# Will this change to a Trainium2 kernel pass its check?

The kernel runs 3 model parts in a row (pe, gru, lumina) on the 8 cores of one Trainium2 chip. It is written with Tile and Bass and kept as a source tree under src/, which a build step joins into one file. The check builds it, runs it in the instruction-level simulator with the race detector on, and compares the outputs with a reference. The source before the change passes.

## The change

~~~diff
--- a/src/gru/layer.py
+++ b/src/gru/layer.py
@@ -1,6 +1,7 @@
 from src.common import tables
 from src.common.lines import Batch
-from src.gru import load, output, steps
+from src.gru import load, output, state, steps
+from src.gru.config import KC
 def prefetch(k):
     up = k.up_done
     for items, mark in ((load.input_weights(k), up[0]), (load.recurrent_weights(k), up[3]), (load.output_weights(k), up[5])):
@@ -12,9 +13,18 @@
         k.pool.after(line, mark)
     load.small(k, batch)
     return batch
-def run(k, y, small, between=()):
-    sb = k.sb
-    g = steps.run(k, y, small, between)
+class Entry:
+    def __init__(self, k, small):
+        self.k, self.g, self.small, self.spread = k, steps.Steps(), small, None
+    def chunk(self, c, mark):
+        if c == 0:
+            steps.first_state(self.k, self.g, self.small)
+        if c < KC:
+            self.spread = state.spread_input(self.k, c, mark)
+        self.last = mark
+def run(k, entry, between=()):
+    sb, g = k.sb, entry.g
+    steps.run(k, g, entry.spread, entry.last, between)
     tables.use(k, tables.ATTENTION)
     late = output.rows(k, g, 4, 2, 0, [(k.dve, g.mul_n[5])], sb.g_y1[:, 1])
     return g, late, lambda: output.rows(k, g, 0, 4, 2, [(k.act, g.sig_z[5])], sb.g_y1[:, 0])
--- a/src/gru/state.py
+++ b/src/gru/state.py
@@ -1,14 +1,12 @@
 from src.common.names import P
 from src.gru.config import EACH, FIRST_BLOCK, KC, SEQ, STEPS
 BANK_A, BANK_B = 5, 6
-def spread_input(k, y):
-    nc, sb = k.nc, k.sb
-    k.dve.after(k.dve, y[KC - 1])
-    for c in range(KC):
-        src = sb.pe_y0[:, c, SEQ * FIRST_BLOCK : SEQ * (FIRST_BLOCK + STEPS)].rearrange("p (s b) -> p s b", b=SEQ)
-        dst = sb.g_xT[:, c].rearrange("p s (two b) -> p s two b", two=2)
-        inst = nc.vector.tensor_copy(dst, src.unsqueeze(2).broadcast_to([P, STEPS, 2, SEQ]))
-    return k.dve.mark(inst)
+def spread_input(k, c, mark):
+    sb = k.sb
+    src = sb.pe_y0[:, c, SEQ * FIRST_BLOCK : SEQ * (FIRST_BLOCK + STEPS)].rearrange("p (s b) -> p s b", b=SEQ)
+    dst = sb.g_xT[:, c].rearrange("p s (two b) -> p s two b", two=2)
+    k.dve.after(k.dve, mark)
+    return k.dve.mark(k.nc.vector.tensor_copy(dst, src.unsqueeze(2).broadcast_to([P, STEPS, 2, SEQ])))
 def compact(k, g, s):
     k.dve.after(k.act, g.heads[s + 1])
     k.dve.after(k.dve, g.tails[s + 1])
--- a/src/gru/steps.py
+++ b/src/gru/steps.py
@@ -21,12 +21,14 @@
             rhs = by_gate[:, cols, EACH * j : EACH * (j + 1)]
             inst = nc.tensor.matmul(out[32 * j : 32 * j + 32, 0:n], lhsT=k.sb.k_ones[0:1, 0:32], rhs=rhs, start=False, stop=True, skip_group_check=True)
     return k.pe.mark(inst)
-def input_part(k, g, s):
-    sb, x = k.sb, k.sb.g_xT[:, :, s]
+def input_r(k, g, s):
+    sb = k.sb
     k.pe.after(k.dve, g.mul_n.get(s - 2))
-    products(k, x, sb.g_w_in, "r", sb.bank(BANKS_A[s % 2]), True, sb.g_b_in[:, :])
+    products(k, sb.g_xT[:, :, s], sb.g_w_in, "r", sb.bank(BANKS_A[s % 2]), True, sb.g_b_in[:, :])
+def input_zn(k, g, s):
+    sb = k.sb
     k.pe.after(k.act, g.sig_z.get(s - 2))
-    return products(k, x, sb.g_w_in, "z n", sb.bank(BANKS_B[s % 2]), True, sb.g_b_in[:, :])
+    return products(k, sb.g_xT[:, :, s], sb.g_w_in, "z n", sb.bank(BANKS_B[s % 2]), True, sb.g_b_in[:, :])
 def keep_xn(k, g, s, mark):
     sb = k.sb
     k.act.after(k.pe, mark)
@@ -63,30 +65,31 @@
     g.new[s] = k.dve.mark(k.nc.vector.tensor_add(sb.g_h[:, (s + 1) % 2], sb.g_n[:, :], sb.g_u[:, :]))
     k.act.after(k.dve, g.new[s])
     k.dve.after(k.dve, g.new[s])
-def run(k, y, small, between):
-    nc, sb = k.nc, k.sb
-    g = Steps()
+def first_state(k, g, small):
     small.done(k.dve)
     small.done(k.pe)
-    first = k.dve.mark(nc.vector.tensor_copy(sb.g_h[:, 0], sb.g_hb[:, :]))
-    g.turned[0], g.heads[0], g.tails[0] = state.turn(k, 0, [(k.dve, y[7])])
-    spread = state.spread_input(k, y)
+    first = k.dve.mark(k.nc.vector.tensor_copy(k.sb.g_h[:, 0], k.sb.g_hb[:, :]))
+    g.turned[0], g.heads[0], g.tails[0] = state.turn(k, 0, [])
+    k.dve.after(k.dve, first)
+def run(k, g, spread, y_last, between):
     for i in range(2):
         k.stream.wait(k.pe, f"g_w_in{i}")
     k.pe.after(k.dve, spread)
-    k.dve.after(k.dve, first)
-    keep_xn(k, g, 0, input_part(k, g, 0))
+    k.pe.after(k.dve, y_last)
+    input_r(k, g, 0)
+    keep_xn(k, g, 0, input_zn(k, g, 0))
     for i in range(8):
         k.stream.wait(k.pe, f"g_w_back{i}")
     for s in range(STEPS):
         ready = gates(k, g, s, state_part(k, g, s))
         if s + 1 < STEPS:
-            mark = input_part(k, g, s + 1)
+            mark = input_zn(k, g, s + 1)
         if s < len(between):
             between[s]()
         g.turned[s + 1], g.heads[s + 1], g.tails[s + 1] = state.turn(k, s + 1, [(k.dve, ready)])
         keep_state(k, g, s)
         if s + 1 < STEPS:
+            input_r(k, g, s + 1)
             keep_xn(k, g, s + 1, mark)
         g.compact[s] = state.compact(k, g, s)
     return g
--- a/src/lumina/attention.py
+++ b/src/lumina/attention.py
@@ -10,7 +10,7 @@
     for h in range(HEADS):
         ps = sb.bank(BANKS_MAX[h])
         for t in range(TILES):
-            inst = nc.tensor.matmul(ps[:, t * TOKENS : (t + 1) * TOKENS], lhsT=sb.l_qa[0:64, h, t * P : (t + 1) * P], rhs=sb.l_ka[0:64, h], start=True, stop=True)
+            inst = nc.tensor.matmul(ps[:, t * TOKENS : (t + 1) * TOKENS], lhsT=sb.l_qa[:, h, t * P : (t + 1) * P], rhs=sb.l_ka[:, h], start=True, stop=True)
         k.dve.after(k.pe, k.pe.mark(inst))
         maxima[h] = k.dve.mark(nc.vector.reduce_max(out=sb.l_m2[:, 2 * h : 2 * h + 2], in_=ps.rearrange("p (t n) -> p t n", t=TILES), axis=AXIS.X))
     ring = softmax.Pass(BANK_ROWS)
@@ -20,7 +20,7 @@
         ps = sb.bank(BANKS_SCORE[h])
         k.pe.after(k.act, rows[h])
         for t in range(TILES):
-            inst = nc.tensor.matmul(ps[:, t * TOKENS : (t + 1) * TOKENS], lhsT=sb.l_ka[0:65, h, t * P : (t + 1) * P], rhs=sb.l_qa[0:65, h], start=True, stop=True)
+            inst = nc.tensor.matmul(ps[:, t * TOKENS : (t + 1) * TOKENS], lhsT=sb.l_ka[:, h, t * P : (t + 1) * P], rhs=sb.l_qa[:, h], start=True, stop=True)
         k.act.after(k.pe, k.pe.mark(inst))
         probs[h] = k.act.mark(nc.scalar.activation(out=sb.l_PT[:, h].rearrange("p t n -> p (t n)"), in_=ps, func=ACT.Exp, scale=SCALE))
     for h in range(HEADS):
--- a/src/lumina/enter.py
+++ b/src/lumina/enter.py
@@ -3,7 +3,7 @@
 from src.common.names import ALU, P
 from src.lumina import load, mod
 from src.lumina.config import EPS, KC, SHIFT_A, XC
-BANK_X, BANK_N, BANKS_ANGLES = 5, 6, (0, 1)
+BANK_X, BANK_N, BANKS_ANGLES = 5, 6, (4, 7)
 def turn(k, rows, mark, bank, out, copier):
     ps = k.sb.bank_bf(bank)[:, 0 : XC * 32]
     k.pe.after(*mark)
@@ -33,15 +33,21 @@
     k.pool.after(k.dve, turn(k, sb.l_n[0:32, :], (k.dve, n), BANK_N, sb.l_nT[:, :, :], k.dve))
     k.x.gather("nall", sb.l_nall[:, :, :, :].rearrange("p r c t -> p r (c t)"), sb.l_nT[:, :, :].rearrange("p c t -> p (c t)"), (k.pool, "mod"))
     return x
-def prepare(k):
-    nc, sb = k.nc, k.sb
+def load_angles(k):
     batch = Batch(k.tc, "l_angles")
+    k.pool.after(k.pe, k.down_done)
     load.angles(k, batch)
-    nc.vector.memset(sb.l_va[:, :, :, :], 1.0)
-    ones = k.dve.mark(nc.vector.memset(sb.l_ka[64:65, :, :], 1.0))
+    return batch
+def tables(k, batch):
+    sb = k.sb
     batch.done(k.pool)
     jobs = [(sb.l_angn[:, i], out[:, :].rearrange("p (c s b) -> p s c b", s=2, b=16)) for i, out in enumerate((sb.l_cosT, sb.l_sinT))]
-    return rope.tables(k, jobs, sb.l_angx, BANKS_ANGLES), ones
+    return rope.tables(k, jobs, sb.l_angx, BANKS_ANGLES)
+def blank(k):
+    nc, sb = k.nc, k.sb
+    nc.vector.memset(sb.l_qa[64:128, :, :], 0.0)
+    nc.vector.memset(sb.l_ka[64:128, :, :], 1.0)
+    return k.dve.mark(nc.vector.memset(sb.l_va[:, :, :, :], 1.0))
 def spread(k, gains):
     nc, sb = k.nc, k.sb
     k.x.arrived(k.dve, "nall")
--- a/src/lumina/layer.py
+++ b/src/lumina/layer.py
@@ -10,18 +10,21 @@
     def __init__(self, k):
         self.k, self.mark = k, None
         self.silu = mod.condition(k)
+        self.batch, self.angles = enter.load_angles(k), None
     def part(self, first, count):
         self.mark = mod.columns(self.k, self.silu, first, count)
         if first + count == 9:
             mod.send(self.k, self.mark)
-    def calls(self):
-        return [lambda: None, lambda: None] + [lambda i=i: self.part(3 * i, 3) for i in range(3)]
-def run(k, g, late, early, y1):
+    def turn_angles(self):
+        self.angles = enter.tables(self.k, self.batch)
+    def calls(self, first):
+        return [first, self.turn_angles] + [lambda i=i: self.part(3 * i, 3) for i in range(3)]
+def run(k, g, late, early, angles, y1):
     sb = k.sb
     x = enter.norm_and_send(k, g, late)
     y1.send(k, 64, 32, sb.g_y1[0:32, 1], (k.act, late))
     y1.send(k, 0, 64, sb.g_y1[0:64, 0], (k.act, early()))
-    angles, ones = enter.prepare(k)
+    ones = enter.blank(k)
     h = enter.spread(k, mod.gains(k))
     turns, v = project.run(k, h, angles, ones)
     mixed = attention.run(k, turns, v)
--- a/src/lumina/plan.py
+++ b/src/lumina/plan.py
@@ -20,10 +20,10 @@
     ("l_nT", L0 + 1536, (P, 6, 32), BF, "l_in", "l_in"),
     ("l_nall", L0 + 2304, (P, 8, 6, 32), BF, "gru_out", "l_in"),
     ("l_xT", L1, (P, 6, 32), BF, "l_in", "l_wo"),
-    ("l_angn", L1 + 384, (P, 2, 2, 32), BF, "l_in", "l_in"),
-    ("l_angx", L0 + 5376, (P, 8, 2, 32, 2), BF, "l_in", "l_in"),
-    ("l_cosT", L1 + 640, (P, 256), BF, "l_in", "l_qkv"),
-    ("l_sinT", L1 + 1152, (P, 256), BF, "l_in", "l_qkv"),
+    ("l_angx", W0 + 84480, (P, 8, 2, 32, 2), BF, "gru", "gru"),
+    ("l_angn", W0 + 86528, (P, 2, 2, 32), BF, "gru", "gru"),
+    ("l_cosT", W0 + 86784, (P, 256), BF, "gru", "l_qkv"),
+    ("l_sinT", W0 + 87296, (P, 256), BF, "gru", "l_qkv"),
     ("l_recv", V0, (P, 8, 384), BF, "l_in", "l_down"),
     ("l_h2all", V0 + 6144, (P, 8, 12, 32), BF, "l_in", "l_ff"),
     ("l_hT", V0 + 12288, (P, 12, 256), BF, "l_in", "l_qkv"),
--- a/src/pe/attention.py
+++ b/src/pe/attention.py
@@ -63,6 +63,7 @@
         for which in range(2):
             k.pe.after(p.turns[i, which].adder, p.turns[i, which].done)
     k.pe.after(k.dve, p.values[last])
+    k.pe.after(k.pool, p.blank)
     tables.use(k, tables.ATTENTION)
     for unit in max_units(k, s, 0):
         unit()
--- a/src/pe/first.py
+++ b/src/pe/first.py
@@ -4,23 +4,22 @@
 LAST = {3: 0, 7: 1, 9: 2}
 def blank(k):
     nc, sb = k.nc, k.sb
-    nc.vector.memset(sb.pe_va[:, :, 64:192], 1.0)
-    nc.vector.memset(sb.pe_qa[64:128, :, :], 0.0)
-    m = k.dve.mark(nc.vector.memset(sb.pe_ka[64:128, :, :], 0.0))
-    k.dve.after(k.dve, m)
-    return k.dve.mark(nc.vector.memset(sb.pe_ka[64:65, :, :], 1.0))
+    k.pool.chain(nc.gpsimd.memset(sb.pe_va[:, :, 64:192], 1.0))
+    k.pool.chain(nc.gpsimd.memset(sb.pe_qa[64:128, :, :], 0.0))
+    return k.pool.chain(nc.gpsimd.memset(sb.pe_ka[64:128, :, :], 1.0))
 def run(k, loads):
     sb = k.sb
     n, p = norm.Norm(), project.Chunks()
-    blank(k)
     loads.consts.done(k.pe)
+    loads.angles.done(k.pool)
+    jobs = [(sb.pe_angn[:, i, c[0] : c[0] + c[1]], columns(out, c)) for c in CHUNKS for i, out in enumerate((sb.pe_cosT, sb.pe_sinT))]
+    tables = rope.tables(k, jobs, sb.pe_angx, (4, 5))
     norm.stats(k, n, 0, loads.x[0])
     norm.rows(k, n, 0)
     norm.stats(k, n, 1, loads.x[1])
     norm.rows(k, n, 1)
     norm.scale(k, n, 0)
     norm.turn(k, n, 0, (0, 1))
-    scaled, bias = project.fold(k, loads.qkv, loads.early)
     marks = {}
     for t in range(2, TILES + 4):
         if t < TILES:
@@ -30,9 +29,7 @@
             norm.scale(k, n, t - 1)
             norm.turn(k, n, t - 1, (0, 1))
         if t == 3:
-            loads.angles.done(k.pool)
-            jobs = [(sb.pe_angn[:, i, c[0] : c[0] + c[1]], columns(out, c)) for c in CHUNKS for i, out in enumerate((sb.pe_cosT, sb.pe_sinT))]
-            tables = rope.tables(k, jobs, sb.pe_angx, (4, 5))
+            scaled, bias = project.fold(k, loads.qkv, loads.early)
         i = LAST.get(t - 3)
         if i is not None:
             project.turn(k, p, i, CHUNKS[i], tables, k.dve if i == 2 else k.pool)
@@ -41,6 +38,6 @@
         if i is not None:
             marks[i] = project.products(k, p, i, CHUNKS[i], [(k.act, n.copied[t - 1]), (k.dve, scaled)])
             project.raw(k, p, i, CHUNKS[i][3], marks[i])
-    k.norms = n
+    k.norms, p.blank = n, blank(k)
     return p
 
--- a/src/pe/layer.py
+++ b/src/pe/layer.py
@@ -12,12 +12,12 @@
         self.x = [Batch(tc, f"x{t}") for t in range(TILES)]
 def start(k):
     loads = Loads(k)
+    load.angles(k, loads.angles)
+    consts.load(k, loads.consts)
     load.x_tiles(k, loads.x)
+    vectors.load_early(k, loads.early)
+    load.projection_weights(k, loads.qkv)
     vectors.load_late(k, loads.late)
-    consts.load(k, loads.consts)
-    load.projection_weights(k, loads.qkv)
-    vectors.load_early(k, loads.early)
-    load.angles(k, loads.angles)
     return loads
 def run(k):
     nc, sb = k.nc, k.sb
@@ -40,7 +40,6 @@
     tables.use(k, tables.GATES)
     gru_layer.prefetch(k)
     lumina_layer.prefetch_early(k)
-    small = gru_layer.small_loads(k, [(k.pe, k.wo_done)])
-    y = mlp.down(k, act, x2_mark)
-    return y, mlp.rows(k, y), small
+    entry = gru_layer.Entry(k, gru_layer.small_loads(k, [(k.pe, k.wo_done)]))
+    return mlp.down(k, act, x2_mark, entry.chunk), entry
 
--- a/src/pe/mlp.py
+++ b/src/pe/mlp.py
@@ -23,7 +23,7 @@
     bias = sb.v_bdls[:, :].unsqueeze(2).broadcast_to([P, KC, OWN])
     k.dve.after(k.dve, ready)
     return act, k.dve.mark(nc.vector.tensor_tensor(out=sb.pe_x2[:, :, :], in0=sb.pe_x2[:, :, :], in1=bias, op=ALU.add))
-def down(k, act, x2_mark):
+def down(k, act, x2_mark, follow):
     nc, sb = k.nc, k.sb
     y = {}
     for m in range(KC):
@@ -42,6 +42,7 @@
         y[m] = k.dve.mark(
             nc.vector.scalar_tensor_tensor(out=sb.pe_y0[:, m], in0=ps, scalar=vectors.col(k, "pe_ls_m", m), in1=sb.pe_x2[:, m], op0=ALU.mult, op1=ALU.add)
         )
+        follow(m, y[m])
     k.down_done = k.pe.n
     return y
 def rows(k, y):
--- a/src/schedule.py
+++ b/src/schedule.py
@@ -2,18 +2,20 @@
 from src.gru import layer as gru
 from src.lumina import layer as lumina
 from src.pe import layer as pe
+from src.pe import mlp
 def run(k):
     sb = k.sb
     y0, y1, y2 = Rows(k, "y0", 160, 1024), Rows(k, "y1", 96, 768), Rows(k, "y2", 32, 1536)
-    with k.tc.tile_critical(name="pe"):
-        y, (wide, narrow), small = pe.run(k)
-        y0.send(k, 0, 128, sb.pe_y0n[:, 0], (k.act, wide))
-        y0.send(k, 128, 32, sb.pe_y0n[0:32, 1], (k.dve, narrow))
-    with k.tc.tile_critical(name="gru_lumina"):
+    with k.tc.tile_critical(name="trunk"):
+        y, entry = pe.run(k)
         lumina.prefetch_late(k)
         beside = lumina.Beside(k)
-        g, late, early = gru.run(k, y, small, beside.calls())
-        rows = lumina.run(k, g, late, early, y1)
+        def rows_of_y0():
+            wide, narrow = mlp.rows(k, y)
+            y0.send(k, 0, 128, sb.pe_y0n[:, 0], (k.act, wide))
+            y0.send(k, 128, 32, sb.pe_y0n[0:32, 1], (k.dve, narrow))
+        g, late, early = gru.run(k, entry, beside.calls(rows_of_y0))
+        rows = lumina.run(k, g, late, early, beside.angles, y1)
         y2.send(k, 0, 32, sb.l_yn[:, :], (k.act, rows))
         k.x.departed(k.pool, k.x.sent)
         for out in (y0, y1, y2):
~~~

## Review

Nothing has been printed yet beyond the change itself. The change moves the GRU entry, the y0 rows, the lumina angle tables and the blanking of pe_qa, pe_ka and pe_va. Which files does src/ hold, so that the wait helpers, memory plans and bank lists can be found?

~~~text
$ wc -l src/*
    1 src/NAME
  206 src/build.py
   29 src/common/arena.py
   30 src/common/consts.py
   26 src/common/exchange.py
   29 src/common/lines.py
    7 src/common/names.py
   38 src/common/norm.py
   19 src/common/results.py
   42 src/common/rope.py
   53 src/common/softmax.py
   23 src/common/stream.py
    6 src/common/tables.py
   60 src/common/vectors.py
    5 src/gru/config.py
   20 src/gru/layer.py
   18 src/gru/load.py
   21 src/gru/output.py
   23 src/gru/plan.py
   29 src/gru/state.py
   92 src/gru/steps.py
   40 src/lumina/attention.py
   10 src/lumina/config.py
   54 src/lumina/enter.py
   30 src/lumina/layer.py
   21 src/lumina/load.py
   51 src/lumina/mlp.py
   33 src/lumina/mod.py
   38 src/lumina/output.py
   56 src/lumina/plan.py
   62 src/lumina/project.py
   19 src/lumina/reduce.py
   35 src/main.py
   71 src/pe/attention.py
   13 src/pe/config.py
   45 src/pe/first.py
   45 src/pe/layer.py
   32 src/pe/load.py
   59 src/pe/mlp.py
   40 src/pe/norm.py
   48 src/pe/output.py
   45 src/pe/plan.py
   84 src/pe/project.py
   23 src/schedule.py
 1731 total
~~~

The listing showed src/lumina/plan.py at 56 lines, and the change moves l_angx, l_angn, l_cosT and l_sinT to offsets above W0. Which tiles does this plan place there, and with which first and last phases?

~~~text
$ cat -n src/lumina/plan.py | sed -n '1,56p'
1	from src.common.names import BF, F32, P
2	from src.pe.plan import A0
3	W0 = 68608
4	V0 = 4096
5	L0, L1 = A0, A0 + 29184 + 18048
6	ROWS = (
7	    ("l_w_qkv", W0, (P, 12, 576), BF, "down", "l_qkv"),
8	    ("l_w_o", W0 + 13824, (P, 2, 1536), BF, "down", "l_wo"),
9	    ("l_w_mod", W0 + 19968, (P, 12, 1152), BF, "gru", "gru"),
10	    ("l_w_gate", W0 + 47616, (P, 12, 512), BF, "gru", "l_ff"),
11	    ("l_w_up", W0 + 59904, (P, 12, 512), BF, "gru", "l_ff"),
12	    ("l_w_down", W0 + 72192, (P, 4, 1536), BF, "gru", "l_down"),
13	    ("l_silu", 3264, (P, 12), BF, "start", "gru"),
14	    ("l_modown", 3296, (P, 9), F32, "start", "gru"),
15	    ("l_mod", 3360, (P, 8, 9), F32, "start", "end"),
16	    ("l_g1", 3648, (P, 12), F32, "start", "end"),
17	    ("l_g2", 3712, (P, 12), F32, "start", "end"),
18	    ("l_th", 3776, (P, 12), F32, "start", "gru"),
19	    ("l_n", L0, (P, 768), BF, "l_in", "l_in"),
20	    ("l_nT", L0 + 1536, (P, 6, 32), BF, "l_in", "l_in"),
21	    ("l_nall", L0 + 2304, (P, 8, 6, 32), BF, "gru_out", "l_in"),
22	    ("l_xT", L1, (P, 6, 32), BF, "l_in", "l_wo"),
23	    ("l_angn", L1 + 384, (P, 2, 2, 32), BF, "l_in", "l_in"),
24	    ("l_angx", L0 + 5376, (P, 8, 2, 32, 2), BF, "l_in", "l_in"),
25	    ("l_cosT", L1 + 640, (P, 256), BF, "l_in", "l_qkv"),
26	    ("l_sinT", L1 + 1152, (P, 256), BF, "l_in", "l_qkv"),
27	    ("l_recv", V0, (P, 8, 384), BF, "l_in", "l_down"),
28	    ("l_h2all", V0 + 6144, (P, 8, 12, 32), BF, "l_in", "l_ff"),
29	    ("l_hT", V0 + 12288, (P, 12, 256), BF, "l_in", "l_qkv"),
30	    ("l_sq", V0 + 18432, (P, 3, 256), BF, "l_qkv", "l_qkv"),
31	    ("l_rs", V0 + 19968, (P, 3, 256), F32, "l_qkv", "l_qkv"),
32	    ("l_ln", V0 + 23040, (P, 3, 256), F32, "l_qkv", "l_qkv"),
33	    ("l_qg", V0 + 26112, (P, 3, 256), BF, "l_qkv", "l_qkv"),
34	    ("l_t1", V0 + 27648, (P, 3, 256), BF, "l_qkv", "l_qkv"),
35	    ("l_t2", V0 + 29184, (P, 3, 256), BF, "l_qkv", "l_qkv"),
36	    ("l_qa", V0 + 30720, (P, 3, 256), BF, "l_in", "l_att"),
37	    ("l_ka", V0 + 32256, (P, 3, 256), BF, "l_in", "l_att"),
38	    ("l_va", V0 + 33792, (P, 2, 3, 128), BF, "l_in", "l_att"),
39	    ("l_PT", V0 + 35328, (P, 3, 2, 256), BF, "l_att", "l_att"),
40	    ("l_lnr", V0 + 38400, (P, 2, 256), F32, "l_att", "l_att"),
41	    ("l_rl", V0 + 40448, (P, 2, 256), F32, "l_att", "l_att"),
42	    ("l_m2", V0 + 42496, (P, 6), F32, "l_att", "l_att"),
43	    ("l_mix", V0 + 42528, (P, 2, 256), BF, "l_att", "l_wo"),
44	    ("l_send", V0 + 43552, (P, 8, 12, 32), BF, "l_wo", "l_down"),
45	    ("l_x2", V0 + 18432, (P, 12, 32), F32, "l_wo", "l_down"),
46	    ("l_x2b", V0 + 19968, (P, 12, 32), BF, "l_wo", "l_wo"),
47	    ("l_c", V0 + 20736, (P, 12, 32), F32, "l_wo", "l_wo"),
48	    ("l_sq2", V0 + 22272, (P, 12, 32), BF, "l_wo", "l_wo"),
49	    ("l_rstd", V0 + 23040, (P, 2, 32), F32, "l_wo", "l_wo"),
50	    ("l_h2", V0 + 23296, (P, 12, 32), BF, "l_wo", "l_wo"),
51	    ("l_hid", V0 + 24064, (P, 4, 256), BF, "l_ff", "l_down"),
52	    ("l_sg", V0 + 26112, (P, 2, 256), F32, "l_ff", "l_ff"),
53	    ("l_c2", V0 + 28160, (P, 12, 32), F32, "l_down", "l_down"),
54	    ("l_y", V0 + 29696, (P, 12, 32), BF, "l_down", "end"),
55	    ("l_yn", V0 + 30464, (32, 1536), BF, "l_down", "end"),
56	)
~~~

Those lines show l_w_down at W0 + 72192 with 4 x 1536 x 2 bytes, so it ends at W0 + 84480, where the changed l_angx begins; W0 is 68608, so the four tiles span 153088 to 156416. Which pe tiles lie at those bytes, and until which phase?

~~~text
$ cat -n src/pe/plan.py | sed -n '1,45p'
1	from src.common.names import BF, F32, P
2	W_QKV, W_O, W_UP, W_DN, A0 = 4096, 10240, 26624, 92160, 157696
3	X_TILES = W_DN + 45056
4	DN_HEAD = 20
5	ROWS = (
6	    ("w_qkv", W_QKV, (P, 3, 8, P), BF, "start", "qkv"),
7	    ("w_o", W_O, (P, 8, 1024), BF, "start", "wo"),
8	    ("w_up", W_UP, (P, 8, 8, 512), BF, "start", "up"),
9	    ("w_dn", W_DN, (P, DN_HEAD, 1024), BF, "start", "down"),
10	    ("w_dn_tail", W_DN + DN_HEAD * 2048, (P, 32 - DN_HEAD, 1024), BF, "att", "down"),
11	    ("pe_x", X_TILES, (P, 10, 1024), BF, "start", "qkv"),
12	    ("pe_hT", A0, (P, 8, 1280), BF, "start", "qkv"),
13	    ("pe_hn", A0 + 20480, (P, 2, 1024), BF, "start", "qkv"),
14	    ("pe_qb", A0 + 24576, (P, 2, 512), BF, "start", "qkv"),
15	    ("pe_t1", A0 + 26624, (P, 2, 512), BF, "start", "qkv"),
16	    ("pe_t2", W_DN + 40960, (P, 2, 512), BF, "start", "qkv"),
17	    ("pe_cvb", A0 + 28672, (P, P), F32, "start", "qkv"),
18	    ("pe_qa", A0 + 29184, (P, 2, 1280), BF, "start", "att"),
19	    ("pe_ka", A0 + 34304, (P, 2, 1280), BF, "start", "att"),
20	    ("pe_va", A0 + 39424, (P, 10, 256), BF, "start", "att"),
21	    ("pe_cosT", A0 + 44544, (P, 1280), BF, "start", "qkv"),
22	    ("pe_sinT", A0 + 47104, (P, 1280), BF, "start", "qkv"),
23	    ("pe_mixall", A0 + 49664, (P, 8, 160), BF, "start", "wo"),
24	    ("v_bqkv", A0 + 53504, (1, 3, P), BF, "start", "qkv"),
25	    ("pe_angn", A0 + 52224, (P, 2, 10, 32), BF, "start", "qkv"),
26	    ("pe_angx", W_DN + 43008, (P, 8, 2, 32, 2), BF, "start", "qkv"),
27	    ("pe_PT0", A0, (P, 10, 512), BF, "att", "att"),
28	    ("pe_PT1", A0 + 10240, (P, 10, 512), BF, "att", "att"),
29	    ("pe_m2", A0 + 20480, (P, 2, 8, 2), F32, "att", "att"),
30	    ("pe_m1", A0 + 20608, (P, 2, 8), F32, "att", "att"),
31	    ("pe_ln", A0 + 20672, (P, 512), F32, "att", "att"),
32	    ("pe_rl", A0 + 22720, (P, 512), F32, "att", "att"),
33	    ("pe_mix", A0 + 24768, (P, 8, 160), BF, "att", "wo"),
34	    ("pe_xo", A0 + 44544, (P, 2, 1024), BF, "att", "att"),
35	    ("pe_xT", A0 + 52224, (P, 8, 160), BF, "att", "wo"),
36	    ("pe_x2", A0, (P, 8, 160), F32, "wo", "down"),
37	    ("pe_x2b", A0 + 5120, (P, 8, 160), BF, "wo", "wo"),
38	    ("pe_c", A0 + 7680, (P, 8, 160), F32, "wo", "wo"),
39	    ("pe_sq", A0 + 12800, (P, 8, 160), BF, "wo", "wo"),
40	    ("pe_h2", A0 + 15360, (P, 8, 160), BF, "wo", "up"),
41	    ("pe_rstd", A0 + 17920, (P, 2, 160), F32, "wo", "wo"),
42	    ("pe_hid", A0 + 29184, (P, 32, 160), BF, "up", "down"),
43	    ("pe_y0", A0 + 19200, (P, 8, 160), BF, "down", "gru_out"),
44	    ("pe_y0n", A0 + 21760, (P, 2, 1024), BF, "down", "gru"),
45	)
~~~

The lumina plan gives the changed tiles the phase gru, so the GRU's own tiles are live beside them. Which byte ranges do the GRU tiles take, and do any reach 153088 to 156416?

~~~text
$ cat -n src/gru/plan.py | sed -n '1,23p'
1	from src.common.names import BF, F32, P
2	from src.pe.plan import A0
3	W0 = 4096
4	G0 = A0 + 29184 + 10240
5	ROWS = (
6	    ("g_w_in", W0, (P, 6, 2304), BF, "down", "gru"),
7	    ("g_w_back", W0 + 27648, (P, 6, 2304), BF, "down", "gru"),
8	    ("g_w_o", W0 + 55296, (P, 6, 768), BF, "down", "gru_out"),
9	    ("g_h", G0, (P, 2, 192), F32, "down", "gru"),
10	    ("g_hb", G0 + 1536, (P, 192), BF, "down", "gru"),
11	    ("g_hT", G0 + 1920, (P, 6, 7, 32), BF, "down", "gru_out"),
12	    ("g_xT", G0 + 4608, (P, 6, 6, 32), BF, "down", "gru_out"),
13	    ("g_b_in", G0 + 6912, (1, 2304), BF, "down", "gru"),
14	    ("g_b_o", G0 + 11520, (1, 768), BF, "down", "gru_out"),
15	    ("g_r", A0 + 25856, (P, 192), F32, "gru", "gru"),
16	    ("g_z", A0 + 26624, (P, 192), F32, "gru", "gru"),
17	    ("g_xn", A0 + 34688, (P, 2, 192), F32, "gru", "gru"),
18	    ("g_u", A0 + 28160, (P, 192), F32, "gru", "gru"),
19	    ("g_t", A0 + 28928, (P, 192), F32, "gru", "gru"),
20	    ("g_n", A0 + 29696, (P, 192), F32, "gru", "gru"),
21	    ("g_hC", A0 + 33536, (P, 6, 6, 16), BF, "gru", "gru_out"),
22	    ("g_y1", A0 + 30464, (P, 2, 768), BF, "gru", "l_in"),
23	)
~~~

The plans showed that w_dn_tail, live through down, covers bytes 133120 to 157696, so the moved angle tiles follow it; GRU tiles below 153088 or above A0 do not meet them. Which banks and waits do the GRU steps use?

~~~text
$ cat -n src/gru/steps.py | sed -n '1,80p'
1	from src.common.names import ACT, ALU
2	from src.gru import state
3	from src.gru.config import EACH, GROUPS, KC, STEPS
4	BANKS_A, BANKS_B = (0, 1), (2, 3)
5	GATES = {"r": slice(0, 1), "z": slice(1, 2), "r n": slice(0, 3, 2), "z n": slice(1, 3)}
6	class Steps:
7	    def __init__(self):
8	        self.sig_z, self.mul_n, self.copied, self.turned, self.heads, self.tails = {}, {}, {}, {}, {}, {}
9	        self.new, self.compact = {}, {}
10	def products(k, lhs, w, gates, out, start, bias=None):
11	    nc, cols = k.nc, GATES[gates]
12	    n = EACH * len(range(3)[cols])
13	    for c in range(KC):
14	        by_gate = w[:, c].rearrange("p (g n) -> p g n", g=3)
15	        for j in range(GROUPS):
16	            rhs = by_gate[:, cols, EACH * j : EACH * (j + 1)]
17	            inst = nc.tensor.matmul(out[32 * j : 32 * j + 32, 0:n], lhsT=lhs[:, c], rhs=rhs, start=start and c == 0, stop=c == KC - 1, skip_group_check=True)
18	    if bias is not None:
19	        by_gate = bias.rearrange("p (g n) -> p g n", g=3)
20	        for j in range(GROUPS):
21	            rhs = by_gate[:, cols, EACH * j : EACH * (j + 1)]
22	            inst = nc.tensor.matmul(out[32 * j : 32 * j + 32, 0:n], lhsT=k.sb.k_ones[0:1, 0:32], rhs=rhs, start=False, stop=True, skip_group_check=True)
23	    return k.pe.mark(inst)
24	def input_part(k, g, s):
25	    sb, x = k.sb, k.sb.g_xT[:, :, s]
26	    k.pe.after(k.dve, g.mul_n.get(s - 2))
27	    products(k, x, sb.g_w_in, "r", sb.bank(BANKS_A[s % 2]), True, sb.g_b_in[:, :])
28	    k.pe.after(k.act, g.sig_z.get(s - 2))
29	    return products(k, x, sb.g_w_in, "z n", sb.bank(BANKS_B[s % 2]), True, sb.g_b_in[:, :])
30	def keep_xn(k, g, s, mark):
31	    sb = k.sb
32	    k.act.after(k.pe, mark)
33	    k.act.after(k.dve, g.new.get(s - 2))
34	    g.copied[s] = k.act.mark(k.nc.scalar.copy(sb.g_xn[:, s % 2], sb.bank(BANKS_B[s % 2])[:, EACH : 2 * EACH]))
35	def state_part(k, g, s):
36	    sb, h = k.sb, k.sb.g_hT[:, :, s]
37	    k.pe.after(k.act, g.heads[s])
38	    k.pe.after(k.dve, g.tails[s])
39	    first = products(k, h, sb.g_w_back, "r n", sb.bank(BANKS_A[s % 2]), False)
40	    k.pe.after(k.act, g.copied[s])
41	    return first, products(k, h, sb.g_w_back, "z", sb.bank(BANKS_B[s % 2]), False)
42	def gates(k, g, s, marks):
43	    nc, sb = k.nc, k.sb
44	    a, b = sb.bank(BANKS_A[s % 2]), sb.bank(BANKS_B[s % 2])
45	    old = sb.g_h[:, s % 2]
46	    k.act.after(k.pe, marks[0])
47	    sig_r = k.act.mark(nc.scalar.activation(out=sb.g_r[:, :], in_=a[:, 0:EACH], func=ACT.Sigmoid))
48	    k.act.after(k.pe, marks[1])
49	    k.act.after(k.dve, g.new.get(s - 1))
50	    g.sig_z[s] = k.act.mark(nc.scalar.activation(out=sb.g_z[:, :], in_=b[:, 0:EACH], func=ACT.Sigmoid))
51	    k.dve.after(k.act, sig_r)
52	    g.mul_n[s] = k.dve.chain(nc.vector.tensor_mul(sb.g_t[:, :], sb.g_r[:, :], a[:, EACH : 2 * EACH]))
53	    k.act.after(k.dve, k.dve.mark(nc.vector.tensor_add(sb.g_t[:, :], sb.g_t[:, :], sb.g_xn[:, s % 2])))
54	    tanh = k.act.mark(nc.scalar.activation(out=sb.g_n[:, :], in_=sb.g_t[:, :], func=ACT.Tanh))
55	    k.dve.after(k.act, tanh)
56	    k.dve.chain(nc.vector.tensor_sub(sb.g_u[:, :], old, sb.g_n[:, :]))
57	    k.dve.after(k.act, g.sig_z[s])
58	    k.dve.chain(nc.vector.tensor_mul(sb.g_u[:, :], sb.g_u[:, :], sb.g_z[:, :]))
59	    k.dve.after(k.pe, g.turned[s])
60	    return k.dve.mark(nc.vector.tensor_add(sb.g_hb[:, :], sb.g_n[:, :], sb.g_u[:, :]))
61	def keep_state(k, g, s):
62	    sb = k.sb
63	    g.new[s] = k.dve.mark(k.nc.vector.tensor_add(sb.g_h[:, (s + 1) % 2], sb.g_n[:, :], sb.g_u[:, :]))
64	    k.act.after(k.dve, g.new[s])
65	    k.dve.after(k.dve, g.new[s])
66	def run(k, y, small, between):
67	    nc, sb = k.nc, k.sb
68	    g = Steps()
69	    small.done(k.dve)
70	    small.done(k.pe)
71	    first = k.dve.mark(nc.vector.tensor_copy(sb.g_h[:, 0], sb.g_hb[:, :]))
72	    g.turned[0], g.heads[0], g.tails[0] = state.turn(k, 0, [(k.dve, y[7])])
73	    spread = state.spread_input(k, y)
74	    for i in range(2):
75	        k.stream.wait(k.pe, f"g_w_in{i}")
76	    k.pe.after(k.dve, spread)
77	    k.dve.after(k.dve, first)
78	    keep_xn(k, g, 0, input_part(k, g, 0))
79	    for i in range(8):
80	        k.stream.wait(k.pe, f"g_w_back{i}")
~~~

The change calls state.turn from the first chunk of the down projection and spreads one chunk at a time. Which banks, engines and waits does state.turn use?

~~~text
$ cat -n src/gru/state.py | sed -n '1,29p'
1	from src.common.names import P
2	from src.gru.config import EACH, FIRST_BLOCK, KC, SEQ, STEPS
3	BANK_A, BANK_B = 5, 6
4	def spread_input(k, y):
5	    nc, sb = k.nc, k.sb
6	    k.dve.after(k.dve, y[KC - 1])
7	    for c in range(KC):
8	        src = sb.pe_y0[:, c, SEQ * FIRST_BLOCK : SEQ * (FIRST_BLOCK + STEPS)].rearrange("p (s b) -> p s b", b=SEQ)
9	        dst = sb.g_xT[:, c].rearrange("p s (two b) -> p s two b", two=2)
10	        inst = nc.vector.tensor_copy(dst, src.unsqueeze(2).broadcast_to([P, STEPS, 2, SEQ]))
11	    return k.dve.mark(inst)
12	def compact(k, g, s):
13	    k.dve.after(k.act, g.heads[s + 1])
14	    k.dve.after(k.dve, g.tails[s + 1])
15	    return k.dve.mark(k.nc.vector.tensor_copy(k.sb.g_hC[:, :, s], k.sb.g_hT[:, :, s + 1, 0:SEQ]))
16	def turn(k, s, ready):
17	    nc, sb = k.nc, k.sb
18	    a, b = sb.bank_bf(BANK_A)[:, 0:P], sb.bank_bf(BANK_B)[:, 0:P]
19	    for line, mark in ready:
20	        k.pe.after(line, mark)
21	    first = k.pe.mark(nc.tensor.transpose(a, sb.g_hb[:, 0:P], sb.k_ident[:, :]))
22	    nc.tensor.transpose(b[0:64], sb.g_hb[:, P:EACH], sb.k_ident[:, :])
23	    second = k.pe.mark(nc.tensor.transpose(b[64:128], sb.g_hb[:, P:EACH], sb.k_ident[:, :]))
24	    k.act.after(k.pe, first)
25	    head = k.act.mark(nc.scalar.copy(sb.g_hT[:, 0:4, s], a.rearrange("p (j b) -> p j b", b=32)))
26	    tail = b.rearrange("p (pair odd b) -> p pair odd b", odd=2, b=32)
27	    k.dve.after(k.pe, second)
28	    nc.vector.tensor_copy(sb.g_hT[0:64, 4:6, s], tail[0:64, :, 0])
29	    return second, head, k.dve.mark(nc.vector.tensor_copy(sb.g_hT[64:128, 4:6, s], tail[64:128, :, 1]))
~~~

The down projection now interleaves the GRU entry, and mlp.rows now runs within GRU step 0. Which PSUM banks and waits do mlp.down and mlp.rows use?

~~~text
$ cat -n src/pe/mlp.py | sed -n '1,59p'
1	from src.common import vectors
2	from src.common.names import ACT, ALU, P
3	from src.pe.config import HIDDEN, KC, OWN
4	from src.pe.plan import DN_HEAD
5	HC = HIDDEN // P
6	BANKS = (0, 1, 2, 3, 6, 7, 4, 5)
7	BANKS_ROWS = (6, 7)
8	def up(k, ready):
9	    nc, sb = k.nc, k.sb
10	    act = {}
11	    k.pe.after(k.dve, ready)
12	    for j in range(HC):
13	        ps = sb.bank(BANKS[j % 8])[:, 0:OWN]
14	        if j % 4 == 0:
15	            k.stream.wait(k.pe, f"w_up{j // 4}")
16	        k.pe.after(k.act, act.get(j - 8))
17	        for c in range(KC):
18	            inst = nc.tensor.matmul(ps, lhsT=sb.w_up[:, j // 4, c, (j % 4) * P : (j % 4 + 1) * P], rhs=sb.pe_h2[:, c], start=(c == 0), stop=(c == KC - 1))
19	        k.act.after(k.pe, k.pe.mark(inst))
20	        act[j] = k.act.mark(nc.scalar.activation(out=sb.pe_hid[:, j], in_=ps, func=ACT.Gelu_apprx_tanh, bias=vectors.col(k, "pe_b_up", j), scale=1.0))
21	        if j % 4 == 3:
22	            k.up_done[j // 4] = k.pe.n
23	    bias = sb.v_bdls[:, :].unsqueeze(2).broadcast_to([P, KC, OWN])
24	    k.dve.after(k.dve, ready)
25	    return act, k.dve.mark(nc.vector.tensor_tensor(out=sb.pe_x2[:, :, :], in0=sb.pe_x2[:, :, :], in1=bias, op=ALU.add))
26	def down(k, act, x2_mark):
27	    nc, sb = k.nc, k.sb
28	    y = {}
29	    for m in range(KC):
30	        ps = sb.bank(BANKS[m % 4])[:, 0:OWN]
31	        k.pe.after(k.act, act[24 + m % 4])
32	        k.pe.after(k.dve, y.get(m - 4))
33	        for j in range(HC):
34	            if m == 0:
35	                k.pe.after(k.act, act[j])
36	                if j % 4 == 0:
37	                    k.stream.wait(k.pe, f"w_dn{j // 4}")
38	            w = sb.w_dn[:, j] if j < DN_HEAD else sb.w_dn_tail[:, j - DN_HEAD]
39	            inst = nc.tensor.matmul(ps, lhsT=w[:, m * P : (m + 1) * P], rhs=sb.pe_hid[:, j], start=(j == 0), stop=(j == HC - 1))
40	        k.dve.after(k.pe, k.pe.mark(inst))
41	        k.dve.after(k.dve, x2_mark)
42	        y[m] = k.dve.mark(
43	            nc.vector.scalar_tensor_tensor(out=sb.pe_y0[:, m], in0=ps, scalar=vectors.col(k, "pe_ls_m", m), in1=sb.pe_x2[:, m], op0=ALU.mult, op1=ALU.add)
44	        )
45	    k.down_done = k.pe.n
46	    return y
47	def rows(k, y):
48	    nc, sb = k.nc, k.sb
49	    a, b = sb.bank_bf(BANKS_ROWS[0]), sb.bank_bf(BANKS_ROWS[1])[0:32]
50	    for m in range(KC):
51	        k.pe.after(k.dve, y[m])
52	        nc.tensor.transpose(a[:, m * P : (m + 1) * P], sb.pe_y0[:, m, 0:P], sb.k_ident[:, :])
53	        inst = nc.tensor.transpose(b[:, m * P : (m + 1) * P], sb.pe_y0[:, m, P:OWN], sb.k_ident[:, :])
54	    turned = k.pe.mark(inst)
55	    for line in (k.act, k.dve):
56	        line.after(k.pe, turned)
57	        k.x.departed(line, k.x.sent)
58	    wide = k.act.mark(nc.scalar.copy(sb.pe_y0n[:, 0], a))
59	    return wide, k.dve.mark(nc.vector.tensor_copy(sb.pe_y0n[0:32, 1], b))
~~~

src/gru/layer.py imports Batch from src/common/lines.py, which was not open yet. How do after, mark, chain, done and the counter n act there?

~~~text
$ cat -n src/common/lines.py | sed -n '1,29p'
1	class Line:
2	    def __init__(self, tc, engine, name):
3	        self.e, self.name = engine, name
4	        self.sem = tc.alloc_semaphore(f"line_{name}")
5	        self.n = 0
6	        self.seen = {}
7	    def mark(self, inst):
8	        inst.then_inc(self.sem, 1)
9	        self.n += 1
10	        return self.n
11	    def chain(self, inst):
12	        value = self.mark(inst)
13	        self.after(self, value)
14	        return value
15	    def after(self, line, value):
16	        if value and self.seen.get(line.name, 0) < value:
17	            self.e.wait_ge(line.sem, value)
18	            self.seen[line.name] = value
19	class Batch:
20	    def __init__(self, tc, name):
21	        self.name, self.sem, self.n = name, tc.alloc_semaphore(f"batch_{name}"), 0
22	    def load(self, engine, out, in_):
23	        engine.dma_start(out=out, in_=in_).then_inc(self.sem, 16)
24	        self.n += 16
25	        return self
26	    def done(self, line):
27	        if line.seen.get(self.name, 0) < self.n:
28	            line.e.wait_ge(self.sem, self.n)
29	            line.seen[self.name] = self.n
~~~

Hazards named. First: mlp.rows fills banks 6 and 7 in step 0, and turn(1) refills bank 6 after waiting just for ready. Second: g_r and g_z meet pe_mix bytes, and rows held a departed wait. Where do departed, sent and gather occur?

~~~text
$ grep -rnE 'departed|\.sent|gather\(|arrived\(|scatter|blank\(|BANKS? ?=|BANK_[A-Z]+(, [A-Z_]+)* =|BANKS_[A-Z]+(, [A-Z_]+)* =' src
src/pe/first.py:5:def blank(k):
src/pe/first.py:15:    blank(k)
src/pe/output.py:4:BANKS = (0, 1, 2, 3)
src/pe/output.py:5:BANKS_NORM = (4, 5)
src/pe/output.py:27:        k.x.arrived(k.pe, f"mix{j}")
src/pe/mlp.py:6:BANKS = (0, 1, 2, 3, 6, 7, 4, 5)
src/pe/mlp.py:7:BANKS_ROWS = (6, 7)
src/pe/mlp.py:57:        k.x.departed(line, k.x.sent)
src/pe/project.py:4:BANK_Q, BANK_K, BANKS_TURN, BANKS_V = 2, 3, (4, 5), (6, 7)
src/pe/attention.py:5:BANKS_MAX, BANKS_SCORE, BANKS_OUT = (0, 2), (4, 5), (6, 7)
src/pe/attention.py:58:    k.x.scatter(f"mix{j}", sb.pe_mixall[:, :, own : own + each], sb.pe_mix[:, :, own : own + each])
src/gru/state.py:3:BANK_A, BANK_B = 5, 6
src/gru/steps.py:4:BANKS_A, BANKS_B = (0, 1), (2, 3)
src/schedule.py:18:        k.x.departed(k.pool, k.x.sent)
src/schedule.py:20:            out.arrived(k, k.sp)
src/common/arena.py:3:BANK = 512
src/common/results.py:11:    def arrived(self, k, line):
src/common/results.py:13:            k.x.arrived(line, key)
src/common/exchange.py:4:        self.left, self.sent = tc.alloc_semaphore("exchange_left"), 0
src/common/exchange.py:8:            self.arrived(*behind)
src/common/exchange.py:11:        self.sent += self.nc.gpsimd.remote_dma_broadcast_local_sem_inc
src/common/exchange.py:13:        return self.sent
src/common/exchange.py:14:    def gather(self, key, dst, src, behind=None):
src/common/exchange.py:16:    def scatter(self, key, dst, src, behind=None):
src/common/exchange.py:18:    def arrived(self, line, key):
src/common/exchange.py:23:    def departed(self, line, sent):
src/lumina/reduce.py:6:    k.x.departed(line, free)
src/lumina/reduce.py:11:    k.x.scatter(key, k.sb.l_recv[:, :, :], k.sb.l_send[:, :, :, :].rearrange("p s m t -> p s (m t)"), (k.pool, behind))
src/lumina/reduce.py:14:    k.x.arrived(k.pe, key)
src/lumina/output.py:5:BANKS, BANK_SUM, BANKS_NORM = (0, 1, 2, 6), 7, (3, 4)
src/lumina/output.py:37:    k.x.gather("h2", sb.l_h2all[:, :, :, :].rearrange("p r c t -> p r (c t)"), sb.l_h2[:, :, :].rearrange("p c t -> p (c t)"), (k.pool, "att"))
src/lumina/layer.py:30:    return mlp.run(k, x2, sum_mark, k.x.sent)
src/lumina/mlp.py:4:BANKS_GATE, BANKS_UP, BANKS_DOWN, BANK_SUM, BANK_ROWS = (0, 2), (1, 6), (3, 4, 5, 7), 0, 1
src/lumina/mlp.py:8:    k.x.arrived(k.pe, "h2")
src/lumina/project.py:4:BANKS_MEAN, BANKS_V = (3, 4, 5), (6, 7)
src/lumina/mod.py:4:BANK = 7
src/lumina/mod.py:28:    k.x.gather("mod", sb.l_mod[:, :, :], sb.l_modown[:, :])
src/lumina/mod.py:31:    k.x.arrived(k.dve, "mod")
src/lumina/enter.py:6:BANK_X, BANK_N, BANKS_ANGLES = 5, 6, (0, 1)
src/lumina/enter.py:34:    k.x.gather("nall", sb.l_nall[:, :, :, :].rearrange("p r c t -> p r (c t)"), sb.l_nT[:, :, :].rearrange("p c t -> p (c t)"), (k.pool, "mod"))
(42 lines in all)
~~~

The rows of y0 are now sent inside GRU step 0. Does the send in src/common/results.py make the tensor engine wait for the copy on k.act, or does another engine take that wait?

~~~text
$ cat -n src/common/results.py | sed -n '1,19p'
1	from src.common.names import BF, CORES
2	class Rows:
3	    def __init__(self, k, name, rows, width):
4	        self.name, self.pieces = name, []
5	        self.buf = k.nc.dram_tensor(f"rows_{name}", [CORES, rows, width], BF)
6	    def send(self, k, at, n, src, ready):
7	        key = f"{self.name}_{at}"
8	        k.pool.after(*ready)
9	        k.x.send(key, self.buf[:, at : at + n, :], src, repeat="R p f -> S R p f")
10	        self.pieces.append(key)
11	    def arrived(self, k, line):
12	        for key in self.pieces:
13	            k.x.arrived(line, key)
14	        line.e.clobber_nop([line.e.lower_ap(self.buf[:, :, :])])
15	    def store(self, k, out, blocks, first):
16	        n = CORES * 16
17	        dst = out[first * n : (first + blocks) * n, :].rearrange("(i c b) d -> c i (b d)", c=CORES, b=16)
18	        src = self.buf[:, 16 * first : 16 * (first + blocks), :].rearrange("c (i b) d -> c i (b d)", b=16)
19	        k.nc.sync.dma_start(out=dst, in_=src)
~~~

The send makes k.pool wait for the copy. The steps.py order in the diff is gates, input, between, then turn with just the ready wait, so no printed wait shields bank 6 from turn(1). The grep showed pe_mix sent with scatter and placed the one departed wait before the GRU in mlp.py line 57; pe/output.py holds arrivals, no departed. Bank 6 and the pe_mix bytes need a rule from the race detector. Which lines in docs tell how the detector treats a PSUM read on one engine beside a write on another, and the source bytes of a remote send?

~~~text
$ grep -rnE '[Rr]ace detect|race condition|data race' docs
(library or docs, not printed)
~~~

The docs grep pointed to psum.md lines 189 and 206. What does the rule there demand for one bank and quadrant?

~~~text
$ cat -n docs/trainium-docs/memories/02-psum.md | sed -n '183,210p'
(library or docs, not printed)
~~~

The psum page says the detector reports unordered accesses of two engines to one bank and quadrant. Bank 6 and pe_mix have no order left. Which fault does the check of the changed kernel report?

## Verdict

1. The change joins two tile_critical blocks and moves mlp.rows into GRU step 0, after gates(0) and before turn(1).
2. Bank 6: rows transposes pe_y0 into bank 6 (mlp.py 7, 49-53) and k.act copies it (58). turn(1) transposes into bank 6 again (state.py 3, 18, 22-23). Its one wait is ready, the g_hb mark issued on k.dve before rows (steps.py 60 and the loop in the diff). y0.send puts the copy's mark on k.pool (results.py 8), not k.pe. Earlier, a block border stood between them. Now nothing orders them, and psum.md 206 has the detector report this. It fires.
3. pe_mix: bytes A0+24768 to A0+27328 are sent by scatter (pe/attention.py 58); g_r at A0+25856 and g_z overlap them. The departed wait (mlp.py 57) on k.act now follows gates(0). pe/output.py 27 proves arrivals alone. Open, likely a second race.
4. Angle tiles: 153088 to 156416 lie in w_dn_tail; k.pool waits down_done before loading. Closed.
5. Bank 7: state_part(1) waits tails[1], later on k.dve than narrow. Closed for the read by narrow.
6. Down banks: y_last covers y[4] to y[7]. Closed.
7. Result: data race on bank 6.

Forecast: data race.

## The check

~~~text
tile_stack_pe_gru_lumina.py: 42 modules, 1588 lines
E   concourse.bass_interp.WorkerRaceCondition: Worker process crashed during simulation: 1 (exit code 1), 2 (exit code 1), 3 (exit code 1), 4 (exit code 1), 5 (exit code 1), 6 (exit code 1), 7 (exit code 1), 8 (exit code 1)
E   Worker 1 raised bass_rust.RaceCondition: Single-core race (core 0)
E   WRITE(timed_kernel/g_r_164) without proper synchronization with prior op READ(timed_kernel/pe_mix_143) that updates exchange_left to 16, but this WRITE only waited on exchange_left >= 0. The prior op reads the source of core 0's remote-DMA group 0: 6 of 8 directions arrived; core 0 semaphore 129: arrival value 2, this WRITE is ordered after 16; core 4 semaphore 129: arrival value 4, this WRITE is ordered after 0; core 1 semaphore 129: arrival value 4, this WRITE is ordered after 0; core 5 semaphore 129: arrival value 4, this WRITE is ordered after 0; core 7 semaphore 129: arrival value 4, this WRITE is ordered after 0; core 3 semaphore 129: arrival value 4, this WRITE is ordered after 0 (semaphore values counted in increments since the start of the program).
E   Prior Instruction I-1183 :  PL RemoteDMABroadcastHostgenTriggerAnt out=[dt.bfloat16@timed_kernel/pe_mixall_133_set:[[1280, 128], [160, 8], [1, 64]]] in=[dt.bfloat16@timed_kernel/pe_mix_143_set:[[1280, 128], [160, 8], [1, 64]]] contiguous_bytes=128 remote_sem=129 remote_sem_name=came_mix0 local_sem_update=SyncUpdate(sync_type='semaphore', id=112, ant_name='exchange_left', update_mode='sem-add-imm', update_value=16, update_reg=None) src_stride_d=320 src_stride_i=262144 src_stride_j=0 dst_stride_s=320 dst_stride_i=262144 dst_stride_j=0 dim_i=128 dim_j=1 dst_shared=False cce=0 cce_dtype=0 replica_group_size=8 port_peer_only=False  layer=timed_kernel
E   Current Instruction I-2531 : ACT Activation wait:S[line_pe]>=257 out=[dt.float32@timed_kernel/g_r_164_set:[[192, 128], [1, 192]]] in=[dt.float32@psum_banks_set:[[4096, 128], [1, 192]], 0, 1, 0] func=ActivationFunctionType.Sigmoid  update:S[line_act]++1 layer=timed_kernel
E   Prior READ AP: PhysicalAccessPattern(ap=[[1280, 128], [1, 64]], offset=640, dtype=dt.bfloat16, dynamic_ap_info=None, memref='timed_kernel/pe_mix_143', memsetref='timed_kernel/pe_mix_143_set', shape_register=None, bass_ap=None)
E   Current WRITE AP: PhysicalAccessPattern(ap=[[192, 128], [1, 192]], offset=0, dtype=dt.float32, dynamic_ap_info=None, memref='timed_kernel/g_r_164', memsetref='timed_kernel/g_r_164_set', shape_register=None, bass_ap=None)
E   Shadow view of prior READ:617
E   Shadow view of current WRITE:1677
E   Prior Instruction Traceback:
E     File "test_sim_stack_pe_gru_lumina.py", line 1161, in test_tile_stack_pe_gru_lumina
E       _rtest()
E     File "test_sim_stack_pe_gru_lumina.py", line 867, in test_tile_stack_pe_gru_lumina
E       _ret = tile_stack_pe_gru_lumina_kernel(tc, ins, outs)
E     File "src/main.py:35, in tile_stack_pe_gru_lumina_kernel
E       schedule__run(k)
E     File "src/schedule.py:10, in schedule__run
E       y, entry = pe_layer__run(k)
E     File "src/pe/layer.py:34, in pe_layer__run
E       s = pe_attention__run(k, projected)
E     File "src/pe/attention.py:71, in pe_attention__run
E       pe_attention__weigh(k, s, j, pe_attention__max_units(k, s, j + 1) if j + 1 < len(pe_config__CHUNKS) else ())
E     File "src/pe/attention.py:58, in pe_attention__weigh
E       k.x.scatter(f"mix{j}", sb.pe_mixall[:, :, own : own + each], sb.pe_mix[:, :, own : own + each])
E     File "src/common/exchange.py:17, in scatter
E       return self.send(key, dst, src, behind, rearrange="R p S f -> S p R f")
E     File "src/common/exchange.py:10, in send
E       self.nc.gpsimd.remote_dma_broadcast_einops(dst, src, sem, self.left, **pattern)
E     File "concourse/bass.py", line 830, in remote_dma_broadcast_einops
E   Current Instruction Traceback:
E     File "test_sim_stack_pe_gru_lumina.py", line 1161, in test_tile_stack_pe_gru_lumina
E       _rtest()
E     File "test_sim_stack_pe_gru_lumina.py", line 867, in test_tile_stack_pe_gru_lumina
E       _ret = tile_stack_pe_gru_lumina_kernel(tc, ins, outs)
E     File "src/main.py:35, in tile_stack_pe_gru_lumina_kernel
E       schedule__run(k)
E     File "src/schedule.py:17, in schedule__run
E       g, late, early = gru_layer__run(k, entry, beside.calls(rows_of_y0))
E     File "src/gru/layer.py:27, in gru_layer__run
...
E     File "src/gru/steps.py:49, in gru_steps__gates
E       sig_r = k.act.mark(nc.scalar.activation(out=sb.g_r[:, :], in_=a[:, 0:gru_config__EACH], func=common_names__ACT.Sigmoid))
E   caused by RuntimeError: in instruction I-2531: OpDebugInfo(OpDebugInfoData { op_name: None, tensorizer_id: None, filename: Some("tile_stack_pe_gru_lumina.py"), lineno: Some(273), bass_funcname: Some("gru_steps__gates"), kernel_name: Some("test_tile_stack_pe_gru_lumina:timed_kernel"), 
E   (The other workers' errors are in this exception's `raised`, and on stderr.)
1 failed
~~~

## Finding the cause

The check reports g_r written by k.act while the mix0 send still reads pe_mix, with exchange_left waited at 0; bank 6 is the second open hazard. Banks 4 and 7 for rows could cure that one. Does src/gru/output.py use bank 4, or any bank that the rows and tables touch?

~~~text
$ cat -n src/gru/output.py | sed -n '1,21p'
1	from src.common.names import P
2	from src.gru.config import FIRST_BLOCK, KC, SEQ, UNITS
3	def rows(k, g, first, steps, bank, free, out):
4	    nc, sb = k.nc, k.sb
5	    n, x0 = steps * SEQ, SEQ * (FIRST_BLOCK + first)
6	    ps = sb.bank(bank, 2)[0:n]
7	    for line, mark in free:
8	        k.pe.after(line, mark)
9	    k.pe.after(k.dve, g.compact[first + steps - 1])
10	    for i in range(8):
11	        k.stream.wait(k.pe, f"g_w_o{i}")
12	    for at, width in ((0, 512), (512, 256)):
13	        cols = slice(at, at + width)
14	        for c in range(KC):
15	            lhs = sb.g_hC[:, c, first : first + steps].rearrange("p s b -> p (s b)")
16	            nc.tensor.matmul(ps[:, cols], lhsT=lhs, rhs=sb.g_w_o[:, c, cols], start=(c == 0), stop=False)
17	        for c in range(at // P, (at + width) // P):
18	            nc.tensor.matmul(ps[:, c * P : (c + 1) * P], lhsT=sb.pe_y0[:, c, x0 : x0 + n], rhs=sb.k_ident[:, :], start=False, stop=False)
19	        inst = nc.tensor.matmul(ps[:, cols], lhsT=sb.k_ones[0:1, 0:n], rhs=sb.g_b_o[:, cols], start=False, stop=True)
20	    k.act.after(k.pe, k.pe.mark(inst))
21	    return k.act.mark(nc.scalar.copy(out[0:n], ps[:, 0:UNITS]))
~~~

The run stopped in step 0, so the pe part passed its checks up to there on the reporting worker. The GRU entry begins in layer.py of the changed source. What precedes gates(0) there, as a place for a departed wait on k.act?

~~~text
$ cat -n src/gru/layer.py | sed -n '1,31p'
1	from src.common import tables
2	from src.common.lines import Batch
3	from src.gru import load, output, state, steps
4	from src.gru.config import KC
5	def prefetch(k):
6	    up = k.up_done
7	    for items, mark in ((load.input_weights(k), up[0]), (load.recurrent_weights(k), up[3]), (load.output_weights(k), up[5])):
8	        for key, out, in_ in items:
9	            k.stream.push(key, out, in_, [(k.pe, mark)])
10	def small_loads(k, free):
11	    batch = Batch(k.tc, "gru_small")
12	    for line, mark in free:
13	        k.pool.after(line, mark)
14	    load.small(k, batch)
15	    return batch
16	class Entry:
17	    def __init__(self, k, small):
18	        self.k, self.g, self.small, self.spread = k, steps.Steps(), small, None
19	    def chunk(self, c, mark):
20	        if c == 0:
21	            steps.first_state(self.k, self.g, self.small)
22	        if c < KC:
23	            self.spread = state.spread_input(self.k, c, mark)
24	        self.last = mark
25	def run(k, entry, between=()):
26	    sb, g = k.sb, entry.g
27	    steps.run(k, g, entry.spread, entry.last, between)
28	    tables.use(k, tables.ATTENTION)
29	    late = output.rows(k, g, 4, 2, 0, [(k.dve, g.mul_n[5])], sb.g_y1[:, 1])
30	    return g, late, lambda: output.rows(k, g, 0, 4, 2, [(k.act, g.sig_z[5])], sb.g_y1[:, 0])
~~~

The check named eight crashed workers. Do all the race messages in check.log name g_r and pe_mix, or does some worker report bank 6 or another tile?

~~~text
$ grep -rnE 'without proper synchronization|PsumBankConflict|raised bass_rust|Single-core race' check.log
33:bass_rust.RaceCondition: Single-core race (core 3)
103:bass_rust.RaceCondition: Single-core race (core 1)
173:bass_rust.RaceCondition: Single-core race (core 4)
243:bass_rust.RaceCondition: Single-core race (core 0)
313:bass_rust.RaceCondition: Single-core race (core 5)
383:bass_rust.RaceCondition: Single-core race (core 7)
453:bass_rust.RaceCondition: Single-core race (core 6)
523:bass_rust.RaceCondition: Single-core race (core 2)
590:E   Worker 1 raised bass_rust.RaceCondition: Single-core race (core 0)
591:E   WRITE(timed_kernel/g_r_164) without proper synchronization with prior op READ(timed_kernel/pe_mix_143) that updates exchange_left to 16, but this WRITE only waited on exchange_left >= 0. The prior op reads the source of core 0's remote-DMA group 0: 6 of 8 directions arrived; core 0 semaphore 129: arrival value
~~~

The enter part of lumina takes banks 5 and 6 after the GRU, and its order against the GRU was not read. Does src/lumina/enter.py, as changed, reach bank 4 or 7 or the moved angle tiles without a wait?

~~~text
$ cat -n src/lumina/enter.py | sed -n '1,60p'
1	from src.common import consts, rope
2	from src.common.lines import Batch
3	from src.common.names import ALU, P
4	from src.lumina import load, mod
5	from src.lumina.config import EPS, KC, SHIFT_A, XC
6	BANK_X, BANK_N, BANKS_ANGLES = 5, 6, (4, 7)
7	def turn(k, rows, mark, bank, out, copier):
8	    ps = k.sb.bank_bf(bank)[:, 0 : XC * 32]
9	    k.pe.after(*mark)
10	    for c in range(XC):
11	        inst = k.nc.tensor.transpose(ps[:, c * 32 : (c + 1) * 32], rows[:, c * P : (c + 1) * P], k.sb.k_ident[0:32, 0:32])
12	    copier.after(k.pe, k.pe.mark(inst))
13	    copy = k.nc.scalar.copy if copier is k.act else k.nc.vector.tensor_copy
14	    return copier.mark(copy(out.rearrange("p c t -> p (c t)"), ps))
15	def norm_and_send(k, g, rows_mark):
16	    nc, sb = k.nc, k.sb
17	    y = sb.g_y1[0:32, 1]
18	    k.dve.after(k.act, rows_mark)
19	    for i in range(2):
20	        inst = nc.vector.bn_stats(sb.v_st[0:32, 0, i], y[:, 384 * i : 384 * i + 384])
21	    k.dve.chain(inst)
22	    stats = k.dve.mark(nc.vector.bn_aggr(sb.v_mv[0:32, 0], sb.v_st[0:32, 0].rearrange("p a b -> p (a b)")))
23	    rs = sb.v_rs[0:32, 0:1]
24	    k.pool.after(k.dve, stats)
25	    k.pool.chain(nc.gpsimd.tensor_scalar_add(rs, sb.v_mv[0:32, 0, 1:2], EPS))
26	    root = k.pool.mark(consts.inverse_root(k, rs, 1, 32))
27	    k.dve.after(k.pool, root)
28	    k.dve.after(k.dve, stats)
29	    n = k.dve.mark(nc.vector.tensor_scalar(out=sb.l_n[0:32, :], in0=y, scalar1=sb.v_mv[0:32, 0, 0:1], scalar2=rs, op0=ALU.subtract, op1=ALU.mult))
30	    k.pe.after(k.act, g.heads[6])
31	    k.pe.after(k.dve, g.tails[6])
32	    x = turn(k, y, (k.act, rows_mark), BANK_X, sb.l_xT[:, :, :], k.act)
33	    k.pool.after(k.dve, turn(k, sb.l_n[0:32, :], (k.dve, n), BANK_N, sb.l_nT[:, :, :], k.dve))
34	    k.x.gather("nall", sb.l_nall[:, :, :, :].rearrange("p r c t -> p r (c t)"), sb.l_nT[:, :, :].rearrange("p c t -> p (c t)"), (k.pool, "mod"))
35	    return x
36	def load_angles(k):
37	    batch = Batch(k.tc, "l_angles")
38	    k.pool.after(k.pe, k.down_done)
39	    load.angles(k, batch)
40	    return batch
41	def tables(k, batch):
42	    sb = k.sb
43	    batch.done(k.pool)
44	    jobs = [(sb.l_angn[:, i], out[:, :].rearrange("p (c s b) -> p s c b", s=2, b=16)) for i, out in enumerate((sb.l_cosT, sb.l_sinT))]
45	    return rope.tables(k, jobs, sb.l_angx, BANKS_ANGLES)
46	def blank(k):
47	    nc, sb = k.nc, k.sb
48	    nc.vector.memset(sb.l_qa[64:128, :, :], 0.0)
49	    nc.vector.memset(sb.l_ka[64:128, :, :], 1.0)
50	    return k.dve.mark(nc.vector.memset(sb.l_va[:, :, :, :], 1.0))
51	def spread(k, gains):
52	    nc, sb = k.nc, k.sb
53	    k.x.arrived(k.dve, "nall")
54	    k.dve.after(k.dve, gains)
55	    marks = []
56	    for c in range(KC):
57	        src = sb.l_nall[:, :, c % XC]
58	        dst = sb.l_hT[:, c].rearrange("p (r t) -> p r t", t=32)
59	        marks.append(k.dve.mark(nc.vector.tensor_scalar(out=dst, in0=src, scalar1=sb.l_g1[:, c : c + 1], scalar2=mod.vector(k, SHIFT_A, c), op0=ALU.mult, op1=ALU.add)))
60	    return marks
~~~

output.py takes banks 0 to 3, enter.py gives the angle tables 4 and 7 from step 1 on, and the one printed check.log line that names tiles, 591, gives g_r and pe_mix. The wait belongs before steps.run in layer.py; banks 4 and 7 for rows keep bank 6 for turn. Do these two lines let the check pass?

The message names the write of g_r by sig_r in gates (steps.py 49) against the mix0 send that still reads pe_mix (pe/attention.py 58). g_r at A0 + 25856 lies inside pe_mix, A0 + 24768 plus 2560 bytes. The wait for exchange_left stands in mlp.rows, line 57. The change calls rows from the between hook of step 0, so k.act reaches sig_r before that wait and is ordered after 0 increments. The same move leaves a second missing order: rows fills bank 6, k.act copies it, and turn(1) refills bank 6 on k.pe after waiting just for ready, a mark older than the copy. With rows on bank 4, heads[1], issued on k.act after the copy, is awaited before the angle tables refill it.

~~~diff
--- a/src/gru/layer.py
+++ b/src/gru/layer.py
@@ -24,6 +24,7 @@
         self.last = mark
 def run(k, entry, between=()):
     sb, g = k.sb, entry.g
+    k.x.departed(k.act, k.x.sent)
     steps.run(k, g, entry.spread, entry.last, between)
     tables.use(k, tables.ATTENTION)
     late = output.rows(k, g, 4, 2, 0, [(k.dve, g.mul_n[5])], sb.g_y1[:, 1])
--- a/src/pe/mlp.py
+++ b/src/pe/mlp.py
@@ -4,7 +4,7 @@
 from src.pe.plan import DN_HEAD
 HC = HIDDEN // P
 BANKS = (0, 1, 2, 3, 6, 7, 4, 5)
-BANKS_ROWS = (6, 7)
+BANKS_ROWS = (4, 7)
 def up(k, ready):
     nc, sb = k.nc, k.sb
     act = {}
~~~

The check likely passes. The k.act wait for the mix sends precedes the writes of g_r and g_z, and rows no longer shares bank 6 with turn(1). The remaining risk is a later missing order in the lumina part.

~~~text
tile_stack_pe_gru_lumina.py: 42 modules, 1589 lines
Relative error of output 0 in the simulator: 2.944e-03
Relative error of output 1 in the simulator: 3.911e-03
Relative error of output 2 in the simulator: 4.379e-03
1 passed
~~~

The fix was run again with one part left out at a time (lines of the changed kernel):
- src/gru/layer.py:27: needed; without it: E   concourse.bass_interp.WorkerRaceCondition: Worker process crashed during simulation: 1 (exit code 1), 2 (exit code 1), 3 (exit code 1), 4 (exit code 1), 5 (exit code 1), 6 (exit code 1), 7 (exit c
- src/pe/mlp.py:7: needed; without it: E   concourse.bass_interp.WorkerRaceCondition: Worker process crashed during simulation: 1 (exit code 1), 2 (exit code 1), 3 (exit code 1), 4 (exit code 1), 5 (exit code 1), 6 (exit code 1), 7 (exit c

## Why

In src/pe/attention.py line 58, scatter sends pe_mix, and g_r at A0 + 25856 lies inside its bytes. The change moved mlp.rows, with its wait for exchange_left on k.act, into the between hook of step 0, behind the write of g_r in gates(0). The check reported that write against the mix0 send. With that wait put before steps.run and rows on banks 4 and 7, it passed; leaving out either line brought a WorkerRaceCondition. Both messages are cut before any tile or bank, so bank 6, shared by rows and turn(1), stays an inference.

In the check of the change, the check reported g_r where k.act wrote it ahead of its exchange_left wait; the source before the change and the version that passed put that wait first.

Read before the verdict: src/lumina/plan.py:1-56, src/pe/plan.py:1-45, src/gru/plan.py:1-23, src/gru/steps.py:1-80, src/gru/state.py:1-29, src/pe/mlp.py:1-59, src/common/lines.py:1-29, src/common/results.py:1-19, docs/trainium-docs/memories/02-psum.md:183-210.
